# Will this change to a Trainium2 kernel pass its check?

The kernel runs 3 model parts in a row (gpt2xl, stablelm, starcoder3) on the 8 cores of one Trainium2 chip. It is written with Tile and Bass and kept as a source tree under src/, which a build step joins into one file. The check builds it, runs it in the instruction-level simulator with the race detector on, and compares the outputs with a reference. The source before the change passes.

## The change

~~~diff
--- a/src/common/tables.py
+++ b/src/common/tables.py
@@ -12,7 +12,7 @@
     m.minus_half = p("minus_half", "K", 1792, [128, 1], F32)
     m.zeros = p("zeros", "K", 1600, [128, 64])
     m.warm = p("warm", "K", 1728, [128, 1], F32)
-    m.stage2 = p("stage2", "H", 768, [32, 128])
+    m.stage2 = p("stage2", "C", 35584, [32, 128])
     m.silu_free, m.silu_ready, m.todo = [(), ()], [None, None], Backlog()
     m.y0all = [m.nc.dram_tensor(f"y0all{n}", [8, rows, 1600], BF16)[:, :, :] for n, rows in enumerate((32, 64))]
     m.y2 = m.nc.dram_tensor("y2", [24, 3072], BF16)[:, :]
--- a/src/gpt2xl/front.py
+++ b/src/gpt2xl/front.py
@@ -1,7 +1,8 @@
 from src.common import consts, warm
 from src.common.lines import section
 from src.gpt2xl import config as c
-from src.gpt2xl import head24, loads, norm1, pads, qkv, vectors
+from src.gpt2xl import head24, loads, norm1, pads, project, qkv, vectors
+from src.starcoder3 import constants as constants3
 ORDER = ("S0 C0 S1 T0 S2 C1 S3 T1 V0 C2 S4 T2 v0 V1 C3 S5 T3 v1 V2 C4 C5 S6 A0 v2 T4 C6 A1 T5 A2 T6 "
          "V3 v3 V4 v4 L B0 l V5 v5 B1 B2").split()
 def start(m):
@@ -22,8 +23,7 @@
         w24, owned, b24 = loads.head24(m, s)
         x.append(owned)
         tables = head24.load_tables(m, s)
-        loads.bias_out(m, s)
-        vectors.rest(m, s)
+        bias, sine = loads.bias_out(m, s), vectors.rest(m, s)
         g_a = None
         scaled, centred, turned, xhat_free, leave, used, cols = {}, {}, {}, {}, {}, 0, None
         for step in ORDER:
@@ -63,4 +63,6 @@
                     ready = [mark for i in range(3) for mark in turned[3 * half + i]]
                     qkv.heads(m, s, b, half, bank, cols, w["01"[b > 0]], *ready)
         head24.masks(m, s, tables)
+        project.residual(m, s, owned, bias)
+        constants3.signed_sine(m, s, sine)
 
--- a/src/gpt2xl/head24.py
+++ b/src/gpt2xl/head24.py
@@ -52,7 +52,7 @@
         m.pool.settle()
         m.pool.tick(g.tensor_scalar(m.masks24[i], m.tables[i], m.bounds[2 + i], NEVER, beyond, ALU.mult))
     s.last(m.pool, *m.bounds, *m.tables, *m.masks24)
-def attend(m, s, banks):
+def attend(m, s, banks, beside):
     nc, one, wide = m.nc, m.ident[0:N, 0:N], 4 * N
     marks = []
     for n in range(2):
@@ -65,6 +65,7 @@
     m.dve.wait(marks[-1])
     mark = m.dve.tick(nc.vector.tensor_reduce(m.negm24, m.mx24, AX.X, ALU.max, negate=True))
     s.last(m.dve, m.mx24, m.negm24, banks[0].f32, banks[1].f32)
+    beside()
     row = banks[4].bf16[0:1, 512:512 + N]
     m.pe.wait(mark, *banks[4].freed)
     m.act.wait(m.pe.tick(nc.tensor.transpose(row, m.negm24, one)))
--- a/src/gpt2xl/loads.py
+++ b/src/gpt2xl/loads.py
@@ -29,7 +29,7 @@
     m.stream.load(s, m.wdn, tiled(m.wdn, w[0:768, :]))
     m.stream.load(s, m.wdn6, [(m.wdn6[32 * n:32 * n + 32, :], w[768:800, 400 * n:400 * n + 400]) for n in range(4)])
 def bias_out(m, s):
-    m.stream.load(s, m.rowb, [(m.rowb, m.ins["gpt2xl_b_o"][None, :].partition_broadcast(c.ROWS))])
+    return m.stream.load(s, m.rowb, [(m.rowb, m.ins["gpt2xl_b_o"][None, :].partition_broadcast(c.ROWS))])
 def bias_down(m, s):
     m.stream.load(s, m.rowd, [(m.rowd, m.ins["gpt2xl_b_down"][None, :].partition_broadcast(c.ROWS))])
 
--- a/src/gpt2xl/plan.py
+++ b/src/gpt2xl/plan.py
@@ -33,9 +33,9 @@
     m.rest32 = p("rest32", "F", 17024, [128, 32])
     m.sums6 = p("sums6", "F", 17088, [128, c.HALF])
     m.rowd = p("rowd", "G", 10752, [c.ROWS, c.D])
-    m.stage1 = p("stage1", "H", 0, [26, 128])
-    m.stage1b = p("stage1b", "H", 256, [3, 128])
-    m.stage1c = p("stage1c", "H", 512, [33, 128])
+    m.stage1 = p("stage1", "C", 34816, [26, 128])
+    m.stage1b = p("stage1b", "C", 35072, [3, 128])
+    m.stage1c = p("stage1c", "C", 35328, [33, 128])
     m.st = [p(f"st{i}", "K", at, [128, 4, 6], F32) for i, at in enumerate((2304, 2112))]
     m.mv = [p(f"mv{i}", "K", at, [128, 4], F32) for i, at in enumerate((2400, 2208))]
     m.mx = [p(f"mx{i}", "K", at, [128, 3, 2], F32) for i, at in enumerate((1760, 1824))]
--- a/src/gpt2xl/project.py
+++ b/src/gpt2xl/project.py
@@ -2,27 +2,29 @@
 from src.common import flip, gemm
 from src.gpt2xl import config as c
 ALU = mybir.AluOpType
-def residual(m, s):
+def residual(m, s, *ready):
     m.pool.settle()
+    m.pool.wait(*ready)
     m.pool.tick(m.nc.gpsimd.tensor_tensor(m.xres, m.xown, m.rowb, ALU.add))
     s.last(m.pool, m.xres, m.xown, m.rowb)
 def turned(m, s, half, banks):
-    nc, rows, out, n = m.nc, c.HALVES[half], m.mixT[half], 48
-    pad = m.dve.tick(nc.vector.memset(out[64:128, 12, :], 0.0))
-    s.last(m.dve, out)
-    flat = m.mixown[half][rows].rearrange("p r f -> p (r f)")
+    out, n = m.mixT[half], 48
+    m.dve.tick(m.nc.vector.memset(out[64:128, 12, :], 0.0))
+    flat = m.mixown[half][c.HALVES[half]].rearrange("p r f -> p (r f)")
     ps = flip.transposes(m, s, flat, [(128 * k, 128) for k in range(12)], banks, 8)
-    last = banks[1].bf16[0:64, 4 * n:5 * n]
-    mark = m.pe.tick(nc.tensor.transpose(last, m.mix24[rows], m.ident[rows, rows]))
-    s.last(m.pe, m.mix24, banks[1].f32)
-    a = flip.copied(m, s, m.dve, out[:, 0:8, :], banks[0].bf16[:, 0:8 * n].rearrange("p (k t) -> p k t", t=n), ps[0][1], banks[0])
-    b = flip.copied(m, s, m.act, out[:, 8:12, :], banks[1].bf16[:, 0:4 * n].rearrange("p (k t) -> p k t", t=n), mark, banks[1])
-    b = flip.copied(m, s, m.act, out[0:64, 12, :], last, mark, banks[1])
-    return a, b, pad
-def multiply(m, s, half, n, banks, *ready):
+    view = lambda bank, tiles: bank.bf16[:, 0:tiles * n].rearrange("p (k t) -> p k t", t=n)
+    return (flip.copied(m, s, m.dve, out[:, 0:8, :], view(banks[0], 8), ps[0][1], banks[0]),
+            flip.copied(m, s, m.act, out[:, 8:12, :], view(banks[1], 4), ps[-1][1], banks[1]))
+def turned24(m, s, half, bank):
+    rows, ps = c.HALVES[half], bank.bf16[0:64, 0:48]
+    m.pe.wait(*bank.freed)
+    mark = m.pe.tick(m.nc.tensor.transpose(ps, m.mix24[rows], m.ident[rows, rows]))
+    s.last(m.pe, m.mix24, m.ident, bank.f32)
+    return flip.copied(m, s, m.act, m.mixT[half][0:64, 12, :], ps, mark, bank)
+def multiply(m, s, half, n, banks, *ready, head24=None):
     rows, pair = c.HALVES[half], c.CHUNKS[2 * n:2 * n + 2]
     chains = [[(m.mixT[half][:, k, :], m.wo[:, k, a:a + size]) for k in range(c.KT)] for a, size in pair]
-    outs, read = gemm.beside(m, s, 48, 400, banks, chains, *ready)
+    outs, read = gemm.beside(m, s, 48, 400, banks, chains, *ready, later={12: head24})
     def add():
         m.dve.wait(read)
         for g, (a, size) in enumerate(pair):
--- a/src/gpt2xl/vectors.py
+++ b/src/gpt2xl/vectors.py
@@ -26,7 +26,8 @@
     parts = [(m.stage3[6 * n:6 * n + 6, :], i["starcoder3_" + name].rearrange("(g c) -> g c", c=512)) for n, name in enumerate(("g_a", "b_a"))]
     m.stream.load(s, m.stage3, parts)
     for dst, name in ((m.cosb, "cos"), (m.sinb, "sin")):
-        m.stream.load(s, dst, [(dst, i["starcoder3_" + name][0:1, :].to_broadcast([72, 64]))])
+        mark = m.stream.load(s, dst, [(dst, i["starcoder3_" + name][0:1, :].to_broadcast([72, 64]))])
+    return mark
 def row_parts(stage, v, at, n):
     full = n // 128
     parts = [(stage[at:at + full, :], v[0:full * 128].rearrange("(r c) -> r c", c=128))]
--- a/src/schedule.py
+++ b/src/schedule.py
@@ -36,23 +36,20 @@
     exchanges.scatter_mix(m, x, 0)
     attention.run_b(m, state)
     exchanges.scatter_mix(m, x, 1)
-    with section(m, "own") as s:
-        project.residual(m, s)
-        constants3.signed_sine(m, s)
     with section(m, "b_down") as s:
         loads.bias_down(m, s)
     with section(m, "head24") as s:
-        head24.attend(m, s, m.bank[0:5])
+        head24.attend(m, s, m.bank[0:5], lambda: project.turned(m, s, 1, m.bank[5:7]))
 def gpt2xl_middle(m, x):
     with section(m, "project1") as s:
         pad = norm2.pad(m, s)
-        one = project.turned(m, s, 1, m.bank[0:2])
+        last = project.turned24(m, s, 1, m.bank[0])
         keys3.load(m, s, m.Kn, "k_past", m.pe.mark())
         hidden2.gate_weights(m, s)
-        project.multiply(m, s, 1, 0, m.bank[2:4], *one)()
-        zero = project.turned(m, s, 0, m.bank[6:8])
+        project.multiply(m, s, 1, 0, m.bank[2:4], head24=last)()
+        zero = project.turned(m, s, 0, m.bank[6:8]), project.turned24(m, s, 0, m.bank[1])
         ready = norm2.centre(m, s, 1, project.multiply(m, s, 1, 1, m.bank[4:6])())
-        add = project.multiply(m, s, 0, 0, m.bank[0:2], *zero)
+        add = project.multiply(m, s, 0, 0, m.bank[0:2], *zero[0], head24=zero[1])
         norm2.turn(m, s, 1, m.bank[6:8], ready, pad)
         add()
     exchanges.gather_h2(m, x, 0)
--- a/src/starcoder3/constants.py
+++ b/src/starcoder3/constants.py
@@ -2,8 +2,9 @@
 from src.common.consts import NEVER
 ALU = mybir.AluOpType
 AX = mybir.AxisListType
-def signed_sine(m, s):
+def signed_sine(m, s, ready):
     g = m.nc.gpsimd
+    m.pool.wait(ready)
     m.pool.wait(m.pool.tick(g.tensor_scalar(m.ss[:, 0, :], m.sinb, -1.0, None, ALU.mult)))
     m.pool.tick(g.tensor_copy(m.ss[:, 1, :], m.sinb))
     s.last(m.pool, m.ss, m.sinb)
--- a/src/starcoder3/plan.py
+++ b/src/starcoder3/plan.py
@@ -12,7 +12,7 @@
     m.p8 = p("p8", "D", 16896, [128, c.DIN // 2])
     m.wo3 = p("wo3", "B", 0, [128, c.KT, 384])
     m.gb3 = p("gb3", "K", 1408, [128, 12, 4])
-    m.stage3 = p("stage3", "H", 1024, [12, 512])
+    m.stage3 = p("stage3", "C", 35840, [12, 512])
     m.pick8 = p("pick8", "K", 3808, [128, 48])
     enter(m, p)
     attention(m, p)
~~~

## Review

The diff moves stage1, stage1b, stage1c, stage2 and stage3 from region H to region C at bytes 34816 to 36864. The question here is which other tiles are placed in regions C and H, and at what offsets.

~~~text
$ grep -rnE '"[CH]"' src
src/starcoder3/plan.py:15:    m.stage3 = p("stage3", "H", 1024, [12, 512])
src/starcoder3/plan.py:51:    m.y3low = p("y3low", "H", 3712, [24, 384], F32)
src/starcoder3/plan.py:52:    m.y3 = p("y3", "C", 4096, [24, 384])
src/starcoder3/plan.py:55:    m.mixc = p("mixc", "C", 6400, [128, 24, 24])
src/common/tables.py:15:    m.stage2 = p("stage2", "H", 768, [32, 128])
src/gpt2xl/front.py:37:            elif step[0] == "C":
src/gpt2xl/plan.py:16:    m.mixown = [p(f"mixown{h}", zone, at, [c.HALVES[h].stop, 8, 192]) for h, (zone, at) in enumerate((("C", 30720), ("F", 0)))]
src/gpt2xl/plan.py:27:    m.xres = p("xres", "H", 0, [c.ROWS, c.D], F32)
src/gpt2xl/plan.py:36:    m.stage1 = p("stage1", "H", 0, [26, 128])
src/gpt2xl/plan.py:37:    m.stage1b = p("stage1b", "H", 256, [3, 128])
src/gpt2xl/plan.py:38:    m.stage1c = p("stage1c", "H", 512, [33, 128])
src/gpt2xl/plan.py:62:        setattr(m, name, p(name, "C", at, shape, dtype))
src/stablelm/plan.py:5:    m.wg = p("wg", "C", 0, [128, c.KT, 640])
src/stablelm/plan.py:6:    m.wu = p("wu", "C", 20480, [128, c.KT, 640])
src/stablelm/plan.py:7:    m.wgu = p("wgu", "C", 40960, [128, c.KT, 128])
src/stablelm/plan.py:25:    m.y1 = p("y1own", "C", 0, [24, c.D])
~~~

The result shows region C also holding mixown0 at 30720, wg at 0, wu at 20480, wgu at 40960, y3, mixc, y1own and a named list at src/gpt2xl/plan.py line 62; region H holds xres at 0. Which offsets and shapes does that list have, and where do xown and rowb lie?

~~~text
$ cat -n src/gpt2xl/plan.py | sed -n '1,75p'
1	from src.common.arena import BF16, F32
2	from src.gpt2xl import config as c
3	def place(m):
4	    p = m.arena.place
5	    m.hT = [p(f"hT{h}", "D", h * 9984, [128, c.KT, c.HALF]) for h in range(2)]
6	    tiles = ((9984, c.CUT), (15360, c.KT - c.CUT), (0, c.KT))
7	    m.h2T = [p(f"h2T{i}", "D", at, [128, 8, n, 48]) for i, (at, n) in enumerate(tiles)]
8	    m.recv = [p(f"recv{b}", "D", at, [128, c.D]) for b, at in enumerate((9984, 13184, 0, 3200, 6400, 9600))]
9	    m.wqk = p("wqk", "E", 0, [128, c.KT, 384])
10	    m.wv = p("wv", "E", 9984, [128, c.KT, 192])
11	    m.w24 = p("w24", "E", 14976, [128, c.KT, 192])
12	    m.xt = [p(f"xt{b}", "A", 3200 * b, [128, c.D]) for b in range(c.BLOCKS)]
13	    m.xhat = [p(f"centred{i}", "F", 3072 + 3200 * i, [128, c.D]) for i in range(3)]
14	    m.PT = [p(f"PT{i}", "F", 7680 + 4608 * i, [128, 6, c.HALF]) for i in range(2)]
15	    m.mix = [p(f"mix{h}", "F", 16896 + 1536 * h, [128, 3, 192]) for h in range(2)]
16	    m.mixown = [p(f"mixown{h}", zone, at, [c.HALVES[h].stop, 8, 192]) for h, (zone, at) in enumerate((("C", 30720), ("F", 0)))]
17	    m.mixT = [p(f"mixT{h}", "F", 4096 + 1248 * h, [128, c.KT, 48]) for h in range(2)]
18	    m.xhat2 = p("xhat2", "F", 7680, [c.ROWS, c.D])
19	    m.h2own = [p(f"h2own{h}", "F", 10880 + 1248 * h, [128, c.KT, 48]) for h in range(2)]
20	    m.part = [p(f"part{i}", "F", 4736 + 3200 * i, [128, c.D]) for i in range(2)]
21	    m.QT = [p(f"QT{h}", "G", 2304 * h, [128, c.SLOTS, c.HALF]) for h in range(2)]
22	    m.KTr = [p(f"KTr{h}", "G", 4608 + 2304 * h, [128, c.SLOTS, c.HALF]) for h in range(2)]
23	    m.V = p("V", "G", 9216, [128, c.BLOCKS, c.SLOTS, 65])
24	    m.hid = [p(f"hid{h}", "G", 5376 * h, [128, 6, c.HALF]) for h in range(2)]
25	    m.hid6 = [p(f"hid6{h}", "G", 5376 * h + 4608, [128, c.HALF]) for h in range(2)]
26	    m.y0 = p("y0own", "G", 10752, [c.ROWS, c.D])
27	    m.xres = p("xres", "H", 0, [c.ROWS, c.D], F32)
28	    m.wo = p("wo", "A", 0, [128, c.KT, c.D])
29	    m.wup = p("wup", "B", 0, [128, c.KT, c.FF])
30	    m.wdn = p("wdn", "B", 21504, [128, 6, c.D])
31	    m.wdn6 = p("wdn6", "B", 40704, [128, 400])
32	    m.same = p("same", "F", 16768, [128, 128])
33	    m.rest32 = p("rest32", "F", 17024, [128, 32])
34	    m.sums6 = p("sums6", "F", 17088, [128, c.HALF])
35	    m.rowd = p("rowd", "G", 10752, [c.ROWS, c.D])
36	    m.stage1 = p("stage1", "H", 0, [26, 128])
37	    m.stage1b = p("stage1b", "H", 256, [3, 128])
38	    m.stage1c = p("stage1c", "H", 512, [33, 128])
39	    m.st = [p(f"st{i}", "K", at, [128, 4, 6], F32) for i, at in enumerate((2304, 2112))]
40	    m.mv = [p(f"mv{i}", "K", at, [128, 4], F32) for i, at in enumerate((2400, 2208))]
41	    m.mx = [p(f"mx{i}", "K", at, [128, 3, 2], F32) for i, at in enumerate((1760, 1824))]
42	    m.negm = p("negm", "K", 2432, [128, c.SLOTS, c.BLOCKS])
43	    m.rinv = [p(f"rinv{i}", "K", at, [128, 3], F32) for i, at in enumerate((2496, 2240))]
44	    m.bv = p("bv", "K", 2528, [128, 192])
45	    last_head(m, p)
46	def last_head(m, p):
47	    n, at = c.ROWS, 0
48	    for name, shape, dtype in (
49	            ("xown", [n, c.D], BF16), ("rowb", [n, c.D], BF16),
50	            ("hTown", [128, c.KT, n], BF16), ("b24", [n, 192], BF16), ("qkv24", [n, 192], BF16), ("kT24", [64, n], BF16),
51	            ("table0", [n, 8 * n], F32), ("table1", [n, 8 * n], F32), *((f"bound{i}", [n, 1], F32) for i in range(4)),
52	            ("mask240", [n, 8 * n], BF16), ("mask241", [n, 8 * n], BF16),
53	            ("mix24", [n, 64], BF16),
54	            ("K24", [128, 8, n], BF16),
55	            ("V24", [n, 8, 65], BF16), ("qT24", [128, n], BF16), ("P24", [n, 8, n], BF16),
56	            ("negm24", [n, 1], BF16), ("mx24", [n, 2], F32), ("rinv24", [n, 1], F32)):
57	        if name == "mix24":
58	            at = max(at, 20480)
59	        size = 4 if dtype == F32 else 2
60	        for d in shape[1:]:
61	            size *= d
62	        setattr(m, name, p(name, "C", at, shape, dtype))
63	        at += (size + 31) // 32 * 32
64	    m.tables, m.masks24 = [m.table0, m.table1], [m.mask240, m.mask241]
65	    m.bounds = [m.bound0, m.bound1, m.bound2, m.bound3]
~~~

The result gave xown at C 0, rowb after it, mix24 at 20480 or later, and xres at H 0; the offsets depend on c.ROWS. The moved stages fall inside wu, from C 20480. Where are the stages, xres, rowb, xown and y3low read, written or loaded?

~~~text
$ grep -rnE 'stage(1|2|3|1b|1c)\b|\bm\.(xres|rowb|xown|wu|wg|y3low|sinb|ss|rowd)\b' src
src/starcoder3/output.py:12:    gemm.summed(m, s, m.y3, low, high, m.y3low, mark, bank)
src/starcoder3/constants.py:7:    m.pool.wait(m.pool.tick(g.tensor_scalar(m.ss[:, 0, :], m.sinb, -1.0, None, ALU.mult)))
src/starcoder3/constants.py:8:    m.pool.tick(g.tensor_copy(m.ss[:, 1, :], m.sinb))
src/starcoder3/constants.py:9:    s.last(m.pool, m.ss, m.sinb)
src/starcoder3/constants.py:23:    rows, ps = m.stage3.rearrange("n (p j) -> n j p", j=4), bank.bf16[:, 0:48].rearrange("p (j n) -> p n j", j=4)
src/starcoder3/constants.py:29:    s.last(m.pe, m.stage3, m.ident, bank.f32)
src/starcoder3/plan.py:15:    m.stage3 = p("stage3", "H", 1024, [12, 512])
src/starcoder3/plan.py:51:    m.y3low = p("y3low", "H", 3712, [24, 384], F32)
src/starcoder3/plan.py:57:    m.sinb = p("sinb", "K", 3168, [72, 64])
src/starcoder3/plan.py:58:    m.ss = p("ss", "K", 3296, [72, 2, 64], F32)
src/starcoder3/rotary.py:9:        mark = line.tick(v.tensor_tensor(t2[:, :, b, :], src[:, :, 1 - b, :], m.ss[0:n, b, :].unsqueeze(1).to_broadcast([n, h, 64]), ALU.mult))
src/starcoder3/rotary.py:12:    s.last(line, out, src, m.cosb, m.ss, *tmps)
src/schedule.py:194:        consts.turned(m, s, m.stage1c, m.cols1, 30, 33, m.bank[6])
src/schedule.py:195:        consts.turned(m, s, m.stage2, m.cols2, 0, 32, m.bank[7])
src/common/tables.py:15:    m.stage2 = p("stage2", "H", 768, [32, 128])
src/gpt2xl/norm1.py:5:    return m.xown if b == 6 else m.xt[b], m.st[b % 2][0:n, :, :], m.mv[b % 2][0:n, :], m.xhat[b % 3][0:n, :]
src/gpt2xl/norm2.py:13:    st, mv, out, x = (t[c.HALVES[half]] for t in (m.st[half], m.mv[half], m.xhat2, m.xres))
src/gpt2xl/norm2.py:22:    mark = m.pool.tick(m.nc.gpsimd.tensor_tensor(m.xres, m.xres, m.rowd, ALU.add))
src/gpt2xl/norm2.py:23:    s.last(m.pool, m.xres, m.rowd)
src/gpt2xl/project.py:7:    m.pool.tick(m.nc.gpsimd.tensor_tensor(m.xres, m.xown, m.rowb, ALU.add))
src/gpt2xl/project.py:8:    s.last(m.pool, m.xres, m.xown, m.rowb)
src/gpt2xl/project.py:29:            x = m.xres[rows, a:a + size]
src/gpt2xl/project.py:34:        s.last(m.dve, m.xres, m.st[half], *(b.f32 for b in banks))
src/gpt2xl/front.py:39:                    cols = consts.turned(m, s, m.stage1b, m.cols1, 26, 3, m.bank[4 + used % 4], stage)
src/gpt2xl/front.py:47:                g_a = g_a or consts.turned(m, s, m.stage1, m.cols1, 0, 26, m.bank[4])
src/gpt2xl/plan.py:27:    m.xres = p("xres", "H", 0, [c.ROWS, c.D], F32)
src/gpt2xl/plan.py:35:    m.rowd = p("rowd", "G", 10752, [c.ROWS, c.D])
src/gpt2xl/plan.py:36:    m.stage1 = p("stage1", "H", 0, [26, 128])
src/gpt2xl/plan.py:37:    m.stage1b = p("stage1b", "H", 256, [3, 128])
src/gpt2xl/plan.py:38:    m.stage1c = p("stage1c", "H", 512, [33, 128])
src/gpt2xl/vectors.py:5:    m.nc.vector.memset(m.stage1, 0.0)
src/gpt2xl/vectors.py:6:    m.nc.vector.memset(m.stage1c, 0.0)
src/gpt2xl/vectors.py:8:        rows(m.nc.scalar, m.stage1, m.ins["gpt2xl_" + name], 13 * n, c.D)
src/gpt2xl/vectors.py:14:    t = m.stage1b
src/gpt2xl/vectors.py:19:        parts += row_parts(m.stage1c, i["gpt2xl_" + name], at, n)
src/gpt2xl/vectors.py:20:    parts[-1:] = [(m.stage1c[32:33, a:a + 32], i["gpt2xl_b_up"][768:800][None, :]) for a in range(0, 128, 32)]
src/gpt2xl/vectors.py:21:    m.stream.load(s, m.stage1c, parts)
src/gpt2xl/vectors.py:24:        parts += row_parts(m.stage2, i[name], at, n)
src/gpt2xl/vectors.py:25:    m.stream.load(s, m.stage2, parts)
src/gpt2xl/vectors.py:26:    parts = [(m.stage3[6 * n:6 * n + 6, :], i["starcoder3_" + name].rearrange("(g c) -> g c", c=512)) for n, name in enumerate(("g_a", "b_a"))]
(57 lines in all)
~~~

The earlier listing fixed the region C layout but not how an overlap is guarded. The import in src/gpt2xl/front.py of section from src/common/lines points to that file. How do section, s.last and the marks order reuse of the same bytes?

~~~text
$ cat -n src/common/lines.py | sed -n '1,80p'
1	from contextlib import contextmanager
2	class Line:
3	    def __init__(self, m, name, engine, step=1):
4	        self.name, self.e, self.sem, self.step = name, engine, m.tc.alloc_semaphore("line_" + name), step
5	        self.n, self.seen, self.part = 0, {}, None
6	    def tick(self, inst):
7	        inst.then_inc(self.sem, self.step)
8	        self.n += self.step
9	        return self, self.n, self.part
10	    def wait(self, *marks):
11	        for mark in marks:
12	            if mark is None or mark[2] != self.part or self.seen.get(mark[0].name, 0) >= mark[1]:
13	                continue
14	            self.seen[mark[0].name] = mark[1]
15	            self.e.wait_ge(mark[0].sem, mark[1])
16	    def mark(self):
17	        return self, self.n, self.part
18	    def settle(self):
19	        self.wait(self.mark())
20	class Section:
21	    def __init__(self, m, serial):
22	        self.m, self.ends, self.serial = m, {}, serial
23	    def last(self, line, *tensors):
24	        for t in tensors:
25	            name = t.tensor.name
26	            self.ends.setdefault(name, [self.m.arena.whole[name], {}])[1][line.name] = (line, line.n)
27	    def fill(self, done):
28	        for t, by in self.ends.values():
29	            for line, n in by.values():
30	                done.setdefault((line.sem, n), []).append(t)
31	        for line in self.m.lines:
32	            if line.n:
33	                done.setdefault((line.sem, line.n), [])
34	@contextmanager
35	def section(m, name):
36	    done, s = {}, Section(m, m.sections)
37	    m.sections += 1
38	    for line in m.lines:
39	        line.n, line.seen, line.part = 0, {}, s.serial
40	    with m.tc.tile_critical(name=name, done=done):
41	        yield s
42	        s.fill(done)
43	def make(m):
44	    nc = m.nc
45	    m.sections = 0
46	    m.pe, m.act, m.dve, m.pool, m.sp = (
47	        Line(m, n, e) for n, e in (("pe", nc.tensor), ("act", nc.scalar), ("dve", nc.vector), ("pool", nc.gpsimd), ("sp", nc.sync)))
48	    m.lines = [m.pe, m.act, m.dve, m.pool, m.sp]
~~~

The answer is that xres goes from gpt2xl/project.py to norm2.py and that a wait is skipped when the mark comes from another section, while s.last entries feed tile_critical. The diff edits src/schedule.py and stage1c, stage2 are used at its lines 194-195: what is the order of sections, loads and exchanges?

~~~text
$ cat -n src/schedule.py | sed -n '18,97p'
18	from src.starcoder3 import scores as scores3
19	from src.starcoder3 import values as values3
20	def weights(m, s, names, *after):
21	    for dst, name in names:
22	        m.stream.load(s, dst, tiled(dst, m.ins[name]), *after)
23	def prologue(m):
24	    front.start(m)
25	    vectors.first(m)
26	    consts.make(m)
27	    scratch = m.mixT[0].rearrange("p k t -> p (k t)")
28	    consts.pick(m, scratch[:, 0:128].rearrange("p (r a) -> p r a", r=8))
29	    constants3.pick8(m, scratch[:, 128:192].rearrange("p (r a) -> p r a", r=8))
30	    constants3.make(m)
31	    pads.first(m)
32	def gpt2xl_attention(m, x):
33	    head24.gather(m, x)
34	    state = ({}, {}, {})
35	    attention.run_a(m, state)
36	    exchanges.scatter_mix(m, x, 0)
37	    attention.run_b(m, state)
38	    exchanges.scatter_mix(m, x, 1)
39	    with section(m, "own") as s:
40	        project.residual(m, s)
41	        constants3.signed_sine(m, s)
42	    with section(m, "b_down") as s:
43	        loads.bias_down(m, s)
44	    with section(m, "head24") as s:
45	        head24.attend(m, s, m.bank[0:5])
46	def gpt2xl_middle(m, x):
47	    with section(m, "project1") as s:
48	        pad = norm2.pad(m, s)
49	        one = project.turned(m, s, 1, m.bank[0:2])
50	        keys3.load(m, s, m.Kn, "k_past", m.pe.mark())
51	        hidden2.gate_weights(m, s)
52	        project.multiply(m, s, 1, 0, m.bank[2:4], *one)()
53	        zero = project.turned(m, s, 0, m.bank[6:8])
54	        ready = norm2.centre(m, s, 1, project.multiply(m, s, 1, 1, m.bank[4:6])())
55	        add = project.multiply(m, s, 0, 0, m.bank[0:2], *zero)
56	        norm2.turn(m, s, 1, m.bank[6:8], ready, pad)
57	        add()
58	    exchanges.gather_h2(m, x, 0)
59	    with section(m, "project0") as s:
60	        mark = project.multiply(m, s, 0, 1, m.bank[2:4])()
61	        keys3.turn(m, s, m.bank[4:8], range(3))
62	    exchanges.gather_h2(m, x, 1)
63	    with section(m, "keys") as s:
64	        keys3.turn(m, s, m.bank[4:8], range(3, 9))
65	        up.selector(m, s)
66	    with section(m, "up1a") as s:
67	        ready = norm2.centre(m, s, 0, mark)
68	        norm2.with_bias(m, s, ready)
69	        def loads_of_the_next(mark):
70	            norm2.turn(m, s, 0, m.bank[4:6], ready)
71	            weights(m, s, [(m.wd2, "stablelm_w_down")], mark)
72	            hidden2.up_weights(m, s)
73	            down2.load_selectors(m, s)
74	        up.run(m, s, 1, m.bank[0:4], ((0, 1, 2, 3),), loads_of_the_next)
75	    exchanges.gather_h2(m, x, 2)
76	    with section(m, "up1b") as s:
77	        up.run(m, s, 1, m.bank[0:4], ((4,),))
78	        rest = up.last(m, s, 1, m.bank[2:4])
79	        up.run(m, s, 1, m.bank[0:4], ((5,),))
80	        rest()
81	def block(m, x, b, banks, before=None):
82	    with section(m, f"down{b}") as s:
83	        if before:
84	            before(s)
85	        down.run(m, s, b, banks)
86	        m.sp.wait(m.pe.mark())
87	    exchanges.scatter_part(m, x, b)
88	def gpt2xl_down(m, x):
89	    low, high = m.bank[0:4], m.bank[4:8]
90	    block(m, x, 0, high)
91	    block(m, x, 1, low)
92	    with section(m, "up0") as s:
93	        up.run(m, s, 0, high, [(f,) for f in range(3)])
94	        mark = finish.run(m, s, (0, 1), low, c2.STATS, enter2.statistics(m, s))
95	        hidden2.last_weights(m, s, m.pe.mark())
96	        centred = enter2.centre(m, s, mark)
97	        down2.residual(m, s, centred)
~~~

The lines of src/common/lines.py showed that each section restarts its counts and passes end marks to Tile. The same grep put the readers of stage1c and stage2 at src/schedule.py lines 194-195: in which section do these stand, and what comes before them?

~~~text
$ cat -n src/schedule.py | sed -n '150,215p'
150	        weights(m, s, [(m.wo3, "starcoder3_w_o")])
151	        m.todo.fill(s, 7)
152	        m.todo.flush(s)
153	    exchanges.store_y0(m, 1)
154	    down2.scatter_b(m, x, 0)
155	    with section(m, "rotary3") as s:
156	        turned = rotary3.key(m, s)
157	        q = rotary3.query(m, s, m.bank[4], lambda: m.todo.fill(s, 2))
158	        m.todo.flush(s)
159	        m.act.tick(m.nc.scalar.activation(m.warm, m.minus_half, mybir.ActivationFunctionType.Exp))
160	        s.last(m.act, m.warm, m.minus_half)
161	    down2.scatter_b(m, x, 1)
162	    return q, turned
163	def starcoder3_attend(m, x, q, turned):
164	    past, new = m.bank[1:3], m.bank[3]
165	    with section(m, "scores3") as s:
166	        views, marks = scores3.past_scores(m, s, q, past)
167	        new_mark = scores3.new_scores(m, s, rotary3.key_columns(m, s, m.bank[4], turned), new)
168	        mark = scores3.minus_max(m, s, views, marks, new_mark, new, past, m.bank[0])
169	        warm.keep(m, s, m.bank[5], 3)
170	        marks = scores3.exponentials(m, s, views, mark, new, past)
171	    with section(m, "values3") as s:
172	        values3.run(m, s, marks, m.bank[4], m.bank[0])
173	    values3.gather(m, x)
174	    with section(m, "finish2") as s:
175	        down2.finish(m, s, m.bank[6])
176	    down2.send(m, x)
177	def starcoder3_leave(m, x):
178	    with section(m, "output3") as s:
179	        warm.keep(m, s, m.bank[5], 10)
180	        m.sp.wait(output3.run(m, s, m.bank[4]))
181	    down2.store(m)
182	    output3.gather(m, x)
183	    output3.store(m)
184	def phase(m, sems, outs, *stages):
185	    with exchange.opened(m, outs, sems) as cc:
186	        x = exchange.Phase(m, cc)
187	        for stage in stages:
188	            stage(m, x)
189	        assert x.used == sems, x.used
190	def run(m):
191	    prologue(m)
192	    front.run(m)
193	    with section(m, "vectors") as s:
194	        consts.turned(m, s, m.stage1c, m.cols1, 30, 33, m.bank[6])
195	        consts.turned(m, s, m.stage2, m.cols2, 0, 32, m.bank[7])
196	        constants3.gains(m, s, m.bank[5])
197	    phase(m, 4, [*m.mixown, m.K24, m.V24], gpt2xl_attention)
198	    phase(m, 3, m.h2T, gpt2xl_middle)
199	    phase(m, 5, [*m.recv[0:2], m.h1A, m.h1B, m.y0all[0]], gpt2xl_down)
200	    phase(m, 15, [*m.recv[2:6], m.p16, m.p8, m.q72, m.kn, m.vn, m.mixall, m.recvA, m.recvB, m.y0all[1], m.y1a, m.y1b, m.y2],
201	          ahead, lambda m, x: starcoder3_attend(m, x, *starcoder3_enter(m, x)), starcoder3_leave)
~~~

The order is front, then the section vectors reading stage1c, stage2 and stage3 by gains, then the phases; head24 is the last section before project1. Hazards: load marks for xres and ss, stage bytes against wu, mixown1 read inside the first phase, k-order in gemm.beside, banks 0, 1, 5 and 6. Where are load, beside, transposes, copied, opened and place defined?

~~~text
$ grep -rnE 'def (load|beside|transposes|copied|turned|opened|gate_weights|up_weights|place|scatter_mix|gains|pad|head24|gather)\b|later|^(ROWS|HALVES|KT|D|HALF|FF|CHUNKS|CUT|N) ?=|wo3|m\.(wu|wgu)\b' src
src/starcoder3/config.py:2:KT = 24
src/starcoder3/output.py:10:    pairs = [(one, m.x3own), (one, m.bo3w)] + [(m.mixc[:, h, :], m.wo3[:, h, :]) for h in range(24)]
src/starcoder3/output.py:14:def gather(m, x):
src/starcoder3/values.py:25:def gather(m, x):
src/starcoder3/project.py:3:def load(m, s, *after):
src/starcoder3/project.py:20:    (low, high), mark = gemm.twins(m, s, 24, 448, bank, pairs, ready[0], later={9: ready[1], 17: ready[2]})
src/starcoder3/constants.py:22:def gains(m, s, bank):
src/starcoder3/plan.py:3:def place(m):
src/starcoder3/plan.py:13:    m.wo3 = p("wo3", "B", 0, [128, c.KT, 384])
src/starcoder3/rotary.py:3:def turned(m, s, line, out, src, n, tmps, *ready):
src/starcoder3/keys.py:3:def load(m, s, dst, name, *after):
src/schedule.py:150:        weights(m, s, [(m.wo3, "starcoder3_w_o")])
src/common/flip.py:4:def transposes(m, s, src, tiles, banks, split, *ready):
src/common/flip.py:41:def copied(m, s, line, dst, ps, mark, bank, *free):
src/common/arena.py:28:    def place(self, name, zone, at, shape, dtype=BF16):
src/common/gemm.py:2:def chain(m, s, out, bank, pairs, *ready, later=None):
src/common/gemm.py:6:        m.pe.wait(*(later or {}).get(k, ()))
src/common/gemm.py:18:def twins(m, s, rows, cols, bank, pairs, *ready, later=None):
src/common/gemm.py:23:        m.pe.wait((later or {}).get(k))
src/common/gemm.py:28:def beside(m, s, rows, cols, banks, chains, *ready, later=None):
src/common/gemm.py:32:        m.pe.wait((later or {}).get(k))
src/common/stream.py:8:    def load(self, s, dst, parts, *after, reads=(), by=None):
src/common/tables.py:3:def place(m):
src/common/consts.py:21:def turned(m, s, stage, cols, at, n, bank, *ready):
src/common/exchange.py:10:    def gather(self, pattern, *sends, **sizes):
src/common/exchange.py:33:def opened(m, outs, sems):
src/build.py:158:def load(name):
src/build.py:181:    def place(name):
src/gpt2xl/config.py:3:KT = 13
src/gpt2xl/config.py:5:FF = 800
src/gpt2xl/config.py:7:CHUNKS = [(n * 400, 400) for n in range(4)]
src/gpt2xl/config.py:8:ROWS = 112
src/gpt2xl/config.py:9:HALVES = (slice(0, 48), slice(64, 112))
src/gpt2xl/config.py:10:CUT = 7
src/gpt2xl/config.py:11:def place(b):
src/gpt2xl/norm2.py:6:def pad(m, s):
src/gpt2xl/project.py:9:def turned(m, s, half, banks):
src/gpt2xl/front.py:36:                    pads.later(m, s)
src/gpt2xl/exchanges.py:2:def scatter_mix(m, x, half):
src/gpt2xl/head24.py:10:N = c.ROWS
(60 lines in all)
~~~

The answer places exchange.opened in src/common/exchange.py line 33 and gather at line 10; gemm.beside already takes later and waits one mark per k, and ROWS is 112. Since the diff makes head24 read mixown inside the first phase: who waits for the arrival of mixown?

~~~text
$ cat -n src/common/exchange.py | sed -n '1,60p'
1	from concourse import mybir
2	from concourse.replica_groups import get_cc_xor_peer_info
3	CHIP = [list(range(8))]
4	class Phase:
5	    def __init__(self, m, cc):
6	        self.m, self.cc, self.used = m, cc, 0
7	    def slot(self):
8	        self.used += 1
9	        return self.cc.sems[self.used - 1]
10	    def gather(self, pattern, *sends, **sizes):
11	        self._send("repeat", pattern, sends, sizes)
12	    def scatter(self, pattern, *sends, **sizes):
13	        self._send("rearrange", pattern, sends, sizes)
14	    def _send(self, kind, pattern, sends, sizes):
15	        sem = self.slot()
16	        inc = sum(self.cc.remote_dma_broadcast_einops(out, src, remote_sem=sem, sizes=sizes, **{kind: pattern}) for out, src in sends)
17	        self.cc.wait_inc(sem, inc, acquire=[out for out, _ in sends])
18	    def to_rank0(self, out, *parts):
19	        cc, sem, m = self.cc, self.slot(), self.m
20	        peers = [get_cc_xor_peer_info(rank, rank) for rank in range(1, 8)]
21	        for arm in m.tc.SwitchCoreId([mybir.EngineType.Pool], n=256):
22	            rank = arm.logical % 8
23	            if rank:
24	                peer = get_cc_xor_peer_info(arm.logical, rank, node_id_4=arm.node_id_4)
25	                for at, src in parts:
26	                    cc.remote_dma(out[rank, at:at + src.shape[0]], src, remote_sem=sem, pid=peer.peer_pid,
27	                                  routing_id=peer.peer_routing_id, dma_engine_mask=peer.peer_dma_mask)
28	            else:
29	                cc.wait_entry_barrier(synchronizes=[out])
30	                cc.wait_inc(sem, len(parts) * sum(p.peer_dma_mask.bit_count() for p in peers), acquire=[out[1:8]])
31	        for at, src in parts:
32	            m.nc.sync.dma_start(out[0, at:at + src.shape[0]], src)
33	def opened(m, outs, sems):
34	    return m.tc.collective(replica_groups=CHIP, sems=sems, shared_outs=outs)
~~~

The lines already read leave open whether the loads of xown, rowb and sinb and the stages are ordered with the two new pool steps. The diff appends project.residual and signed_sine to src/gpt2xl/front.py: what is owned, and what stands before them in that section?

~~~text
$ cat -n src/gpt2xl/front.py | sed -n '8,67p'
8	    m.pid = m.nc.sync.partition_id()
9	    with section(m, "start") as s:
10	        for b in range(3):
11	            loads.x(m, s, b, by=m.act)
12	def run(m):
13	    with section(m, "front") as s:
14	        x = [None] * 3
15	        w = {"V": loads.v(m, s)}
16	        x.append(loads.x(m, s, 3))
17	        bv = vectors.of_values(m, s)
18	        x.append(loads.x(m, s, 4))
19	        x.append(loads.x(m, s, 5))
20	        w["0"], w["1"] = loads.qk(m, s)
21	        stage = vectors.of_heads(m, s)
22	        w24, owned, b24 = loads.head24(m, s)
23	        x.append(owned)
24	        tables = head24.load_tables(m, s)
25	        loads.bias_out(m, s)
26	        vectors.rest(m, s)
27	        g_a = None
28	        scaled, centred, turned, xhat_free, leave, used, cols = {}, {}, {}, {}, {}, 0, None
29	        for step in ORDER:
30	            b = int(step[1:] or 0)
31	            if step[0] == "S":
32	                scaled[b] = norm1.statistics(m, s, b, x[b], centred.get(b - 2))
33	                if b == 6:
34	                    pads.attention(m, s)
35	                    pads.head24(m, s)
36	                    pads.later(m, s)
37	            elif step[0] == "C":
38	                if b == 5:
39	                    cols = consts.turned(m, s, m.stage1b, m.cols1, 26, 3, m.bank[4 + used % 4], stage)
40	                centred[b] = norm1.centre(m, s, b, scaled[b], xhat_free.get(b - 3))
41	                if b == 5:
42	                    loads.out(m, s, centred[4], centred[5])
43	                    loads.mlp(m, s)
44	            elif step == "T6":
45	                turned[b] = head24.turn(m, s, centred[b], m.xhat[0][0:c.ROWS, :], m.bank[0:2], g_a)
46	            elif step[0] == "T":
47	                g_a = g_a or consts.turned(m, s, m.stage1, m.cols1, 0, 26, m.bank[4])
48	                turned[b], xhat_free[b] = norm1.turn(m, s, b, centred[b], g_a)
49	                if b == 0:
50	                    warm.keep(m, s, m.bank[7], 5)
51	            elif step[0] == "v":
52	                leave[b](bv)
53	            else:
54	                bank, used = m.bank[4 + used % 4], used + 1
55	                if step[0] == "V":
56	                    leave[b] = qkv.values(m, s, b, bank, w["V"], *turned[b])
57	                elif step == "L":
58	                    qkv24 = head24.project(m, s, bank, b24, w24, *turned[6])
59	                elif step == "l":
60	                    head24.split(m, s, bank, qkv24)
61	                else:
62	                    half = int(step[0] == "B")
63	                    ready = [mark for i in range(3) for mark in turned[3 * half + i]]
64	                    qkv.heads(m, s, b, half, bank, cols, w["01"[b > 0]], *ready)
65	        head24.masks(m, s, tables)
~~~

The earlier grep put load at src/common/stream.py line 8, copied and transposes in src/common/flip.py, beside in src/common/gemm.py and place in src/common/arena.py. What do load and copied return, and where is a bank freed waited for in beside?

~~~text
$ grep -rnE 'freed|return|self\.(whole|queues|lines|sems?|turn|next)\b|Line\(|def load|for .* in parts|dma_start|\.free\b' src/common
src/common/flip.py:10:            m.pe.wait(*bank.freed)
src/common/flip.py:20:    return out
src/common/flip.py:31:            line.wait(mark, *free, *(bank.freed if k == end else ()))
src/common/flip.py:38:            bank.freed = (*(bank.freed if tiles[0] == end else ()), marks[line.name])
src/common/flip.py:40:    return tuple(marks.values())
src/common/flip.py:44:    bank.freed = (mark,)
src/common/flip.py:46:    return mark
src/common/norm.py:8:    return aggregate(m, s, st, mv, n, mark, again)
src/common/norm.py:16:    return mark
src/common/norm.py:25:    return mark
src/common/norm.py:30:    return mark
src/common/warm.py:2:    m.pe.wait(*ready, *bank.freed)
src/common/arena.py:20:        self.freed = ()
src/common/arena.py:27:        self.whole = {b.f32.tensor.name: b.f32 for b in self.bank}
src/common/arena.py:35:        self.whole[t.tensor.name] = t
src/common/arena.py:36:        return t
src/common/gemm.py:3:    m.pe.wait(*ready, *bank.freed)
src/common/gemm.py:11:    return mark
src/common/gemm.py:20:    m.pe.wait(*ready, *bank.freed)
src/common/gemm.py:27:    return parts, mark
src/common/gemm.py:30:    m.pe.wait(*ready, *banks[0].freed, *banks[1].freed)
src/common/gemm.py:40:    return outs, mark
src/common/gemm.py:46:    bank.freed = (a, d)
src/common/lines.py:4:        self.name, self.e, self.sem, self.step = name, engine, m.tc.alloc_semaphore("line_" + name), step
src/common/lines.py:7:        inst.then_inc(self.sem, self.step)
src/common/lines.py:9:        return self, self.n, self.part
src/common/lines.py:17:        return self, self.n, self.part
src/common/lines.py:47:        Line(m, n, e) for n, e in (("pe", nc.tensor), ("act", nc.scalar), ("dve", nc.vector), ("pool", nc.gpsimd), ("sp", nc.sync)))
src/common/stream.py:6:        self.slots = [Line(m, f"load{i}", None, step=16) for i in range(RING)]
src/common/stream.py:8:    def load(self, s, dst, parts, *after, reads=(), by=None):
src/common/stream.py:14:        for to, src in parts:
src/common/stream.py:15:            mark = slot.tick(line.e.dma_start(to, src))
src/common/stream.py:17:        return mark
src/common/stream.py:21:    return parts + ([(dst[0:rest, n, :], src[n * 128:, :])] if rest else [])
src/common/consts.py:18:    queue.dma_start(stage[at:at + full, :], vector[0:full * 128].rearrange("(r c) -> r c", c=128))
src/common/consts.py:20:        queue.dma_start(stage[at + full:at + full + 1, 0:n % 128], vector[full * 128:n][None, :])
src/common/consts.py:23:    m.pe.wait(*ready, *bank.freed)
src/common/consts.py:26:    bank.freed = (mark,)
src/common/consts.py:29:    return mark
src/common/consts.py:37:    return m.pick[:, 48 - first:48 - first + n]
(45 lines in all)
~~~

The answers: each send made by _send is followed by a wait_inc that names the received tile in acquire (exchange.py line 17); owned is the mark norm1.statistics waits for; load returns the last tick of one ring slot. The diff now writes ss at K 3296 before attention instead of after it. Which tiles lie in region K, and how does a ring slot set its part and its waits?

~~~text
$ grep -rnE '"K"|slot\b|slot\.|slots|^RING' src
src/starcoder3/plan.py:14:    m.gb3 = p("gb3", "K", 1408, [128, 12, 4])
src/starcoder3/plan.py:16:    m.pick8 = p("pick8", "K", 3808, [128, 48])
src/starcoder3/plan.py:27:    m.st3 = p("st3", "K", 1952, [128, 6], F32)
src/starcoder3/plan.py:28:    m.mv3 = p("mv3", "K", 2272, [128, 4], F32)
src/starcoder3/plan.py:56:    m.cosb = p("cosb", "K", 3040, [72, 64])
src/starcoder3/plan.py:57:    m.sinb = p("sinb", "K", 3168, [72, 64])
src/starcoder3/plan.py:58:    m.ss = p("ss", "K", 3296, [72, 2, 64], F32)
src/starcoder3/plan.py:59:    m.mask3 = p("mask3", "K", 3904, [3, 2, 3, 12])
src/common/stream.py:2:RING = 8
src/common/stream.py:6:        self.slots = [Line(m, f"load{i}", None, step=16) for i in range(RING)]
src/common/stream.py:7:        m.lines += self.slots
src/common/stream.py:9:        slot, line = self.slots[self.n % RING], by or self.m.sp
src/common/stream.py:11:        if slot.n:
src/common/stream.py:12:            line.wait(slot.mark())
src/common/stream.py:15:            mark = slot.tick(line.e.dma_start(to, src))
src/common/stream.py:16:        s.last(slot, dst, *reads)
src/common/tables.py:5:    m.ident = p("ident", "K", 0, [128, 128])
src/common/tables.py:6:    m.mask_qk = p("mask_qk", "K", 256, [128, 128])
src/common/tables.py:7:    m.mask_kq = p("mask_kq", "K", 512, [128, 128])
src/common/tables.py:8:    m.ones = p("ones", "K", 768, [128, 128])
src/common/tables.py:9:    m.cols1 = p("cols1", "K", 1024, [128, 64], F32)
src/common/tables.py:10:    m.cols2 = p("cols2", "K", 1280, [128, 32], F32)
src/common/tables.py:11:    m.pick = p("pick", "K", 4064, [128, 112])
src/common/tables.py:12:    m.minus_half = p("minus_half", "K", 1792, [128, 1], F32)
src/common/tables.py:13:    m.zeros = p("zeros", "K", 1600, [128, 64])
src/common/tables.py:14:    m.warm = p("warm", "K", 1728, [128, 1], F32)
src/common/exchange.py:7:    def slot(self):
src/common/exchange.py:15:        sem = self.slot()
src/common/exchange.py:19:        cc, sem, m = self.cc, self.slot(), self.m
src/gpt2xl/plan.py:39:    m.st = [p(f"st{i}", "K", at, [128, 4, 6], F32) for i, at in enumerate((2304, 2112))]
src/gpt2xl/plan.py:40:    m.mv = [p(f"mv{i}", "K", at, [128, 4], F32) for i, at in enumerate((2400, 2208))]
src/gpt2xl/plan.py:41:    m.mx = [p(f"mx{i}", "K", at, [128, 3, 2], F32) for i, at in enumerate((1760, 1824))]
src/gpt2xl/plan.py:42:    m.negm = p("negm", "K", 2432, [128, c.SLOTS, c.BLOCKS])
src/gpt2xl/plan.py:43:    m.rinv = [p(f"rinv{i}", "K", at, [128, 3], F32) for i, at in enumerate((2496, 2240))]
src/gpt2xl/plan.py:44:    m.bv = p("bv", "K", 2528, [128, 192])
src/gpt2xl/attention.py:10:            half, slot = UNITS[n + 1]
src/gpt2xl/attention.py:11:            maxes[n + 1] = scores.row_max(m, s, slot, half, m.bank[0:3], 0)
src/gpt2xl/attention.py:13:            half, slot = UNITS[n]
src/gpt2xl/attention.py:14:            row = scores.max_row(m, s, slot, half, odd, (maxes[n],))
src/gpt2xl/attention.py:19:            half, slot = UNITS[n + 1]
(59 lines in all)
~~~

The answer: region K gives ss bytes 3296 to 3808, where pick8 begins, so no other K tile overlaps it; ring slots join m.lines, and a reuse waits for the slot's earlier loads. The same earlier grep put transposes and copied in src/common/flip.py. What does each entry of ps hold, which bank waits exist, and does copied register its destination for mixT?

~~~text
$ cat -n src/common/flip.py | sed -n '1,47p'
1	from concourse import mybir
2	ALU = mybir.AluOpType
3	ACT = mybir.ActivationFunctionType
4	def transposes(m, s, src, tiles, banks, split, *ready):
5	    n, lo, out = src.shape[0], src.start_partition(), []
6	    m.pe.wait(*ready)
7	    for i, (a, r) in enumerate(tiles):
8	        bank, at = (banks[0], i) if i < split else (banks[1], i - split)
9	        if not at:
10	            m.pe.wait(*bank.freed)
11	        ps = bank.bf16[0:r, at * n:(at + 1) * n]
12	        inst = m.nc.tensor.transpose(ps, src[:, a:a + r], m.ident[lo:lo + n, lo:lo + n])
13	        out.append([ps, None, bank])
14	        if i + 1 in (split, len(tiles)):
15	            mark = m.pe.tick(inst)
16	            s.last(m.pe, bank.f32)
17	            for o in out:
18	                o[1] = o[1] or mark
19	    s.last(m.pe, src, m.ident)
20	    return out
21	def scaled(m, s, flipped, dst, gains, biases, *free, first=None, handed=0):
22	    first = first or m.dve
23	    other = m.act if first is m.dve else m.dve
24	    split = next(k for k, (_, _, bank) in enumerate(flipped) if bank is not flipped[0][2])
25	    end = len(flipped) - handed
26	    marks = {}
27	    for line, tiles in ((other, range(split, end)), (first, range(split)), (first, range(end, len(flipped)))):
28	        for k in tiles:
29	            ps, mark, bank = flipped[k]
30	            r, out = ps.shape[0], dst(k)
31	            line.wait(mark, *free, *(bank.freed if k == end else ()))
32	            if line is m.dve:
33	                inst = m.nc.vector.tensor_scalar(out, ps, gains(k, r), biases(k, r), ALU.mult, ALU.add)
34	            else:
35	                inst = m.nc.scalar.activation(out, ps, ACT.Identity, bias=biases(k, r), scale=gains(k, r))
36	        if tiles:
37	            marks[line.name] = line.tick(inst)
38	            bank.freed = (*(bank.freed if tiles[0] == end else ()), marks[line.name])
39	            s.last(line, bank.f32, out, gains(k, r), biases(k, r))
40	    return tuple(marks.values())
41	def copied(m, s, line, dst, ps, mark, bank, *free):
42	    line.wait(mark, *free)
43	    mark = line.tick(m.nc.vector.tensor_copy(dst, ps) if line is m.dve else m.nc.scalar.copy(dst, ps))
44	    bank.freed = (mark,)
45	    s.last(line, dst, bank.f32)
46	    return mark
~~~

The answer: ps entries carry one mark per bank, transposes waits for each bank's freed marks, and copied registers its destination with s.last. Open points are the unread rest of head24.attend, the bodies of hidden2 (as src/schedule.py calls it) and pads, and Tile's handling of overlapping bytes. Does the changed kernel pass the check?

## Verdict

1. The change moves five stages from H to C, computes xres and ss at the end of front, transposes mixown1 inside head24, and moves the transpose of mix24 into a function of its own, turned24.
2. Memory: the stages take C 34816 to 36864. mixown0 ends at 30720+8*192*2=33792, and wgu begins at 40960. wu, from 20480, covers them; its load was not read and likely comes in up1a, after the vectors section reads stage1c and stage2. H then holds xres and the later y3low, so xres no longer overwrites stages. ss, K 3296 to 3808, meets pick8 only at its edge.
3. Loads: section order guarded xres and ss before. Now pool waits for owned, bias and sine. stream.py line 15 takes a slot mark and line 17 returns it; slots join m.lines, so part matches and the wait is kept.
4. mixown1: wait_inc with acquire follows the send (exchange.py line 17), so head24 can wait for it; no peer's send was seen to depend on head24.
5. mixT: copied registers its destination (flip.py line 45). The memset precedes the DVE copy on the same engine, so that mark covers it. beside waits for the head24 mark at k=12 (gemm.py line 32) and for both banks' freed marks (line 30).
6. Weightiest risk: banks 5 and 6 inside attend. It receives banks 0 to 4; its remaining lines are unread, so this stays open but likely harmless. pads and norm1 bodies are also unread. Likely outcome: passes.

Forecast: passes.

## The check

~~~text
tile_stack_gpt2xl_stablelm_starcoder3.py: 46 modules, 1871 lines
Relative error of output 0 in the simulator: 3.965e-03
Relative error of output 1 in the simulator: 5.816e-03
Relative error of output 2 in the simulator: 6.425e-03
1 passed
~~~

## What the pass rests on

The changed kernel passes, so xres in front is safe with the stages out of region H. The earlier grep put place at line 28 of src/common/arena.py. How does place turn a zone and an offset into a tile, and so what would follow if stage1c still shared bytes with xres inside front?

~~~text
$ cat -n src/common/arena.py | sed -n '1,40p'
1	from concourse import mybir
2	BF16, F32 = mybir.dt.bfloat16, mybir.dt.float32
3	P = 128
4	SLAB = 212_800
5	ZONE = dict(
6	    A=0,
7	    B=41_600,
8	    C=84_800,
9	    D=129_856,
10	    E=149_824,
11	    F=166_720,
12	    G=186_688,
13	    H=202_112,
14	    K=208_512,
15	)
16	class Bank:
17	    def __init__(self, nc, n):
18	        self.f32 = nc.alloc_psum_tensor(f"bank{n}", [P, 512], F32)[:]
19	        self.bf16 = self.f32.bitcast(BF16)
20	        self.freed = ()
21	class Arena:
22	    def __init__(self, nc):
23	        self.nc = nc
24	        self.base = (nc.sbuf_base + 31) // 32 * 32
25	        self.slab = nc.alloc_sbuf_tensor("slab", [P, SLAB], mybir.dt.uint8)
26	        self.bank = [Bank(nc, n) for n in range(8)]
27	        self.whole = {b.f32.tensor.name: b.f32 for b in self.bank}
28	    def place(self, name, zone, at, shape, dtype=BF16):
29	        size = 4 if dtype == F32 else 2
30	        for n in shape[1:]:
31	            size *= n
32	        start = ZONE[zone] + at
33	        assert start % 32 == 0 and start + size <= SLAB, (name, start, size)
34	        t = self.nc.alloc_sbuf_tensor_at(name, list(shape), dtype, offset=self.base + start)[:]
35	        self.whole[t.tensor.name] = t
36	        return t
~~~

The verdict left the mechanism that orders overlapping tiles unread; lines.py passes done to tc.tile_critical. Where does lib/concourse/tile.py speak of tile_critical, slots and overlap?

~~~text
$ grep -rnE 'def tile_critical|tile slot|overlap|waiting for tile|alias' lib/concourse/tile.py
(library or docs, not printed)
~~~

arena.py's place puts each tile it makes at a fixed address with alloc_sbuf_tensor_at, and the hits in lib/concourse/tile.py did not show tile slots for it. A stage left under xres would then be overwritten in front. Where in the libraries is the race detector?

~~~text
$ grep -rnE 'RaceCondition|potentially conflicting|happens.before|vector clock|race_detect|detect_race' lib/concourse
(library or docs, not printed)
~~~

The earlier grep listed vectors.py lines 19 to 26 with the loads of stage1c and stage2. Which loads stand between stage1c and sinb, and does any of them carry a wait that pool could inherit?

~~~text
$ cat -n src/gpt2xl/vectors.py | sed -n '1,38p'
1	from concourse import bass
2	from src.common.consts import rows
3	from src.gpt2xl import config as c
4	def first(m):
5	    m.nc.vector.memset(m.stage1, 0.0)
6	    m.nc.vector.memset(m.stage1c, 0.0)
7	    for n, name in enumerate(("g_a", "b_a")):
8	        rows(m.nc.scalar, m.stage1, m.ins["gpt2xl_" + name], 13 * n, c.D)
9	def of_values(m, s):
10	    own = m.ins["gpt2xl_b_v"][bass.ds(m.pid * 192, 192)]
11	    return m.stream.load(s, m.bv, [(m.bv, own[None, :].partition_broadcast(128))])
12	def of_heads(m, s):
13	    q, k = ((lambda lo, n, v=m.ins["gpt2xl_" + name]: v[bass.ds(m.pid * 192 + lo, n)][None, :]) for name in ("b_q", "b_k"))
14	    t = m.stage1b
15	    return m.stream.load(s, t, [(t[0:1, :], q(0, 128)), (t[1:2, 0:64], q(128, 64)), (t[1:2, 64:128], k(0, 64)), (t[2:3, :], k(64, 128))])
16	def rest(m, s):
17	    i, parts = m.ins, []
18	    for name, at, n in (("g_m", 0, c.D), ("b_m", 13, c.D), ("b_up", 26, c.FF)):
19	        parts += row_parts(m.stage1c, i["gpt2xl_" + name], at, n)
20	    parts[-1:] = [(m.stage1c[32:33, a:a + 32], i["gpt2xl_b_up"][768:800][None, :]) for a in range(0, 128, 32)]
21	    m.stream.load(s, m.stage1c, parts)
22	    parts = []
23	    for name, at, n in (("stablelm_g_m", 0, 2048), ("stablelm_b_m", 16, 2048)):
24	        parts += row_parts(m.stage2, i[name], at, n)
25	    m.stream.load(s, m.stage2, parts)
26	    parts = [(m.stage3[6 * n:6 * n + 6, :], i["starcoder3_" + name].rearrange("(g c) -> g c", c=512)) for n, name in enumerate(("g_a", "b_a"))]
27	    m.stream.load(s, m.stage3, parts)
28	    for dst, name in ((m.cosb, "cos"), (m.sinb, "sin")):
29	        mark = m.stream.load(s, dst, [(dst, i["starcoder3_" + name][0:1, :].to_broadcast([72, 64]))])
30	    return mark
31	def row_parts(stage, v, at, n):
32	    full = n // 128
33	    parts = [(stage[at:at + full, :], v[0:full * 128].rearrange("(r c) -> r c", c=128))]
34	    if n % 128:
35	        parts.append((stage[at + full:at + full + 1, 0:n % 128], v[full * 128:n][None, :]))
36	    return parts
~~~

Between stage1c and sinb the loads carry no extra mark; lib/concourse/race_detector.pyi declares RaceCondition, and the race detector's raise point was not read. The wait of pool on bias replaces the old section border for rowb. Does another engine than sp issue loads that would wait for the bias slot?

~~~text
$ grep -rnE 'by=m\.|by=|m\.pool\.wait|stream\.load' src/gpt2xl
src/gpt2xl/norm2.py:21:    m.pool.wait(*read)
src/gpt2xl/project.py:7:    m.pool.wait(*ready)
src/gpt2xl/front.py:12:            loads.x(m, s, b, by=m.act)
src/gpt2xl/head24.py:42:    marks = [m.stream.load(s, dst, [(dst, t[0:8 * N][None, :].partition_broadcast(N))]) for dst, t in zip(m.tables, (keys, queries))]
src/gpt2xl/head24.py:43:    marks.append(m.stream.load(s, m.bounds[0], [(m.bounds[0], rows[0:N][:, None])]))
src/gpt2xl/head24.py:44:    marks.append(m.stream.load(s, m.bounds[1], [(m.bounds[1], index[bass.ds(m.pid, 1)][None, :].partition_broadcast(N))]))
src/gpt2xl/head24.py:48:    m.pool.wait(*ready)
src/gpt2xl/vectors.py:11:    return m.stream.load(s, m.bv, [(m.bv, own[None, :].partition_broadcast(128))])
src/gpt2xl/vectors.py:15:    return m.stream.load(s, t, [(t[0:1, :], q(0, 128)), (t[1:2, 0:64], q(128, 64)), (t[1:2, 64:128], k(0, 64)), (t[2:3, :], k(64, 128))])
src/gpt2xl/vectors.py:21:    m.stream.load(s, m.stage1c, parts)
src/gpt2xl/vectors.py:25:    m.stream.load(s, m.stage2, parts)
src/gpt2xl/vectors.py:27:    m.stream.load(s, m.stage3, parts)
src/gpt2xl/vectors.py:29:        mark = m.stream.load(s, dst, [(dst, i["starcoder3_" + name][0:1, :].to_broadcast([72, 64]))])
src/gpt2xl/loads.py:4:def x(m, s, b, by=None):
src/gpt2xl/loads.py:5:    return m.stream.load(s, m.xt[b], [(m.xt[b], m.ins["gpt2xl_x"][128 * b:128 * b + 128, :])], by=by)
src/gpt2xl/loads.py:11:    return m.stream.load(s, dst, todo)
src/gpt2xl/loads.py:19:    x = m.stream.load(s, m.xown, parts)
src/gpt2xl/loads.py:23:    return w, x, m.stream.load(s, m.b24, parts)
src/gpt2xl/loads.py:25:    m.stream.load(s, m.wo, tiled(m.wo, m.ins["gpt2xl_w_o"]), *after)
src/gpt2xl/loads.py:27:    m.stream.load(s, m.wup, tiled(m.wup, m.ins["gpt2xl_w_up"]))
src/gpt2xl/loads.py:29:    m.stream.load(s, m.wdn, tiled(m.wdn, w[0:768, :]))
src/gpt2xl/loads.py:30:    m.stream.load(s, m.wdn6, [(m.wdn6[32 * n:32 * n + 32, :], w[768:800, 400 * n:400 * n + 400]) for n in range(4)])
src/gpt2xl/loads.py:32:    return m.stream.load(s, m.rowb, [(m.rowb, m.ins["gpt2xl_b_o"][None, :].partition_broadcast(c.ROWS))])
src/gpt2xl/loads.py:34:    m.stream.load(s, m.rowd, [(m.rowd, m.ins["gpt2xl_b_down"][None, :].partition_broadcast(c.ROWS))])
~~~

The answer: by=m.act stands at src/gpt2xl/front.py line 12, in the start section, and the load calls shown in loads.py for front take the sp default unless by is passed. So pool has no seen path to the end of the rowb load except the bias mark. Does the race detector report rowb once that mark is withheld?

The border between front and the former own section made the rowb load complete before pool added rowb to xown. With residual moved into front, the bias mark waited for in src/gpt2xl/project.py takes over that order. Pool's earlier table marks come from loads issued before rowb, and the sine wait stands after the add. Without the bias mark, pool likely reads rowb with no happens-before edge from its DMA, and the race detector should raise RaceCondition on rowb.

~~~diff
--- a/src/gpt2xl/front.py
+++ b/src/gpt2xl/front.py
@@ -63,6 +63,6 @@
                     ready = [mark for i in range(3) for mark in turned[3 * half + i]]
                     qkv.heads(m, s, b, half, bank, cols, w["01"[b > 0]], *ready)
         head24.masks(m, s, tables)
-        project.residual(m, s, owned, bias)
+        project.residual(m, s, owned)
         constants3.signed_sine(m, s, sine)
 
~~~

The build should succeed, and the run should end in a data race: RaceCondition between the DMA that writes rowb and the pool tensor_tensor that reads it in the front section.

~~~text
tile_stack_gpt2xl_stablelm_starcoder3.py: 46 modules, 1871 lines
E   concourse.bass_interp.WorkerRaceCondition: Worker process crashed during simulation: 1 (exit code 1), 2 (exit code 1), 3 (exit code 1), 4 (exit code 1), 5 (exit code 1), 6 (exit code 1), 7 (exit code 1), 8 (exit code 1)
E   Worker 1 raised bass_rust.RaceCondition: Single-core race (core 0)
E   READ(timed_kernel/rowb_174) without proper synchronization with prior op WRITE(timed_kernel/rowb_174) that updates line_load2 to 96, but this READ only waited on line_load2 >= 80. The prior op is SDMA packets on HWDGE queue of SP (qSPDynamicHW) engines 0,1,2,3,4,5,6,7,8,9,10,11,12,13,14,15 (#34 on engine 0).
E   Prior Instruction I-370 :  SP DMACopy wait:S[line_load2]>=80 out=[dt.bfloat16@timed_kernel/rowb_174_set:[[1600, 112], [1, 1600]]] in=[dt.bfloat16@gpt2xl_b_o_set:[[0, 112], [1, 1600]]] queue=qSPDynamicHW mode=Copy oob_is_err=True cce_op=AluOpType.bypass single_packet=False ant_dge_precooked=True  update:S[line_load2]+=16 layer=timed_kernel
E   Current Instruction I-995 :  PL TensorTensor wait:S[line_load3]>=144 out=[dt.float32@timed_kernel/xres_151_set:[[1600, 112], [1, 1600]]] in=[dt.bfloat16@timed_kernel/xown_173_set:[[1600, 112], [1, 1600]], dt.bfloat16@timed_kernel/rowb_174_set:[[1600, 112], [1, 1600]]] op=AluOpType.add  update:S[line_pool]++1 layer=timed_kernel
E   Prior WRITE AP: PhysicalAccessPattern(ap=[[1600, 112], [1, 1600]], offset=0, dtype=dt.bfloat16, dynamic_ap_info=None, memref='timed_kernel/rowb_174', memsetref='timed_kernel/rowb_174_set', shape_register=None, bass_ap=None)
E   Current READ AP: PhysicalAccessPattern(ap=[[1600, 112], [1, 1600]], offset=0, dtype=dt.bfloat16, dynamic_ap_info=None, memref='timed_kernel/rowb_174', memsetref='timed_kernel/rowb_174_set', shape_register=None, bass_ap=None)
E   Shadow view of prior WRITE:452
E   Shadow view of current READ:452
E   Prior Instruction Traceback:
E     File "test_sim_stack_gpt2xl_stablelm_starcoder3.py", line 1161, in test_tile_stack_gpt2xl_stablelm_starcoder3
E       _rtest()
E     File "test_sim_stack_gpt2xl_stablelm_starcoder3.py", line 867, in test_tile_stack_gpt2xl_stablelm_starcoder3
E       _ret = tile_stack_gpt2xl_stablelm_starcoder3_kernel(tc, ins, outs)
E     File "src/main.py:30, in tile_stack_gpt2xl_stablelm_starcoder3_kernel
E       schedule__run(m)
E     File "src/schedule.py:189, in schedule__run
E       gpt2xl_front__run(m)
E     File "src/gpt2xl/front.py:26, in gpt2xl_front__run
E       bias, sine = gpt2xl_loads__bias_out(m, s), gpt2xl_vectors__rest(m, s)
E     File "src/gpt2xl/loads.py:32, in gpt2xl_loads__bias_out
E       return m.stream.load(s, m.rowb, [(m.rowb, m.ins["gpt2xl_b_o"][None, :].partition_broadcast(gpt2xl_config__ROWS))])
E     File "src/common/stream.py:15, in load
E       mark = slot.tick(line.e.dma_start(to, src))
E   Current Instruction Traceback:
E     File "test_sim_stack_gpt2xl_stablelm_starcoder3.py", line 1161, in test_tile_stack_gpt2xl_stablelm_starcoder3
E       _rtest()
E     File "test_sim_stack_gpt2xl_stablelm_starcoder3.py", line 867, in test_tile_stack_gpt2xl_stablelm_starcoder3
E       _ret = tile_stack_gpt2xl_stablelm_starcoder3_kernel(tc, ins, outs)
E     File "src/main.py:30, in tile_stack_gpt2xl_stablelm_starcoder3_kernel
E       schedule__run(m)
E     File "src/schedule.py:189, in schedule__run
E       gpt2xl_front__run(m)
E     File "src/gpt2xl/front.py:66, in gpt2xl_front__run
E       gpt2xl_project__residual(m, s, owned)
E     File "src/gpt2xl/project.py:8, in gpt2xl_project__residual
E       m.pool.tick(m.nc.gpsimd.tensor_tensor(m.xres, m.xown, m.rowb, gpt2xl_project__ALU.add))
E   caused by RuntimeError: in instruction I-995: OpDebugInfo(OpDebugInfoData { op_name: None, tensorizer_id: None, filename: Some("tile_stack_gpt2xl_stablelm_starcoder3.py"), lineno: Some(695), bass_funcname: Some("gpt2xl_project__residual"), kernel_name: Some("test_tile_stack_gpt2xl_stablelm_starcoder3:timed_kernel"), 
E   (The other workers' errors are in this exception's `raised`, and on stderr.)
1 failed
~~~

## Why

In src/gpt2xl/front.py the changed kernel adds rowb to xown near the end of the front section, which also loads rowb. The bias mark, passed to project.residual and waited for by pool in src/gpt2xl/project.py, orders that add after the load. With that mark alone withheld, the run raised RaceCondition: the read of rowb had waited only for line_load2 >= 80, while the load brings it to 96. The stages in region C keep stage1c, read later in the vectors section, off the bytes of xres in region H; no run isolates this, nor the owned, sine and head24 marks. In these runs the add of rowb held behind its load's mark inside one section and failed without it; the source before the change passed with the add in a later section.

Read before the verdict: src/gpt2xl/plan.py:1-75, src/common/lines.py:1-80, src/schedule.py:18-97, src/schedule.py:150-215, src/common/exchange.py:1-60, src/gpt2xl/front.py:8-67, src/common/flip.py:1-47.
